# Will this change to a Trainium2 kernel pass its check?

The kernel runs 3 model parts in a row (ditl, santa, persimmon) on the 8 cores of one Trainium2 chip. It is written with Tile and Bass and kept as a source tree under src/, which a build step joins into one file. The check builds it, runs it in the instruction-level simulator with the race detector on, and compares the outputs with a reference. The source before the change passes.

## The change

~~~diff
--- a/src/common/stream.py
+++ b/src/common/stream.py
@@ -1,5 +1,7 @@
 from concourse import mybir
 DEPTH = 12
+PACE = 3
+CHUNK = 2
 class Stream:
     def __init__(self, env):
         self.env, self.turn, self.gate = env, 0, None
@@ -7,11 +9,18 @@
     def wait_for(self, name):
         self.gate = name
     def load(self, tile, *parts, engine=None):
+        self._section(tile, parts, engine or self.env.nc.sync, len(parts))
+    def paced(self, tile, source):
+        cuts = [slice(k, k + CHUNK) for k in range(0, tile.shape[1], CHUNK)]
+        self._section(tile, [(tile[:, k, :], source[:, k, :]) for k in cuts], self.env.nc.sync, PACE)
+    def _section(self, tile, parts, engine, pace):
         env, sem = self.env, self.sems[self.turn % DEPTH]
         self.turn += 1
         with env.tc.tile_critical(name=f"load{self.turn}", done={(sem, 16 * len(parts)): [tile[:]]}) as section:
-            for out, source in parts:
-                (engine or env.nc.sync).dma_start(out=out, in_=source).then_inc(sem, 16)
+            for i, (out, source) in enumerate(parts):
+                if i >= pace:
+                    engine.wait_ge(sem, 16 * (i - pace + 1))
+                engine.dma_start(out=out, in_=source).then_inc(sem, 16)
         if self.gate is not None:
             wait = mybir.DependencyInfo(mybir.DependencyClass.Sync, mybir.DependencyReason.DATA)
             env.tc.add_manual_dep(section, self.gate, wait, reason="a load held back for an exchange")
--- a/src/ditl/run.py
+++ b/src/ditl/run.py
@@ -75,7 +75,7 @@
 def attention(p, name):
     if name == "a":
         p.env.traffic.go_on()
-        held = {2: ("d.attn.a",), 3: ("d.attn.b",)}
+        held = {1: ("d.attn.a",), 2: ("d.attn.b",), 3: ("d.h.a",)}
         p.env.loom.chain("fold.q", fold.queries(p.env, p.s_columns, held), after=("d.begun", 6), eager=2.0)
     p.env.loom.until("d.attn.a" if name == "a" else "d.attn")
 def output(p, name):
@@ -103,7 +103,7 @@
         loom.until("d.out.c", "d.up.a", "fold.kv")
 def plan_mlp(p):
     env, loom, wide = p.env, p.env.loom, p.roles["wide"]
-    for i in range(4):
+    for i in (0, 1):
         s_load.output_weight(env, i)
     for name in "bc":
         loom.later(f"d.up.{name}", d_mlp.up(env, wide, p.plain if name == "b" else p.line, p.d[name]), after=(f"d.h.{name}", 8))
--- a/src/santa/attend.py
+++ b/src/santa/attend.py
@@ -9,7 +9,7 @@
 def begin(env, loom, roles, slots, pool, g):
     q, k, names = lambda: env[f"s_q_{g.name}"], lambda: env["s_k"], marks(g)
     v = lambda kt: env[f"s_kv_in_{GROUPS[kt // 3].name}"][:, kt % 3, 1, :]
-    before = ["d.fin.b", *marks(GROUPS[0]), "s.half.a"] if g.name == "b" else ["d.fin.a"]
+    before = ["d.fin.b", *marks(GROUPS[0]), "s.product.a"] if g.name == "b" else ["d.fin.a"]
     roles = roles | {"scores": roles[f"scores_{g.name}"]}
     for i, name in enumerate(names):
         at, t = divmod(i, HALVES)
--- a/src/santa/load.py
+++ b/src/santa/load.py
@@ -10,5 +10,5 @@
 def weight(env, name):
     env.stream.columns(env.take(f"s_{name}"), _by_k(env, name))
 def output_weight(env, i):
-    env.stream.columns(env.take(f"s_w_o{i}"), _by_k(env, "w_o")[:, :, 512 * i : 512 * i + 512])
+    env.stream.paced(env.take(f"s_w_o{i}"), _by_k(env, "w_o")[:, :, 512 * i : 512 * i + 512])
 
--- a/src/santa/out.py
+++ b/src/santa/out.py
@@ -15,8 +15,6 @@
         for m in range(first, first + 8):
             pair = lambda k: (env[f"s_w_o{m // 4}"][:, k, m % 4 * P : (m % 4 + 1) * P], mixed[:, k, :])
             yield from accumulating(env, ps[:, m - first, :], K, pair, g.own)
-        if first == 0:
-            yield f"s.half.{g.name}"
         out = x[:, first : first + 8, :]
         env.loom.side("dve", 1.1)
         env.nc.vector.tensor_add(rounded[:, first : first + 8, :], ps[:], out)
--- a/src/santa/plan.py
+++ b/src/santa/plan.py
@@ -10,7 +10,7 @@
     ("s_wq_own0", (P, 512), BF16, "d.attn.a", "d.attn.b", 152864),
     ("s_wq_own1", (P, 512), BF16, "d.attn.a", "d.attn.b", 149792),
     ("s_wq_own2", (P, 512), BF16, "d.attn.a", "d.attn.b", 180352),
-    ("s_wq_own3", (P, 512), BF16, "d.attn.a", "d.out.b", 162272),
+    ("s_wq_own3", (P, 512), BF16, "d.attn.a", "d.out.c", 162272),
     ("s_bq_own", (P, 2), F32, "d.out.a", "d.out.c", 194880),
     ("s_bq", (P, 8, 2), F32, "d.attn.a", "d.fin.b", 194816),
     ("s_wq0", (P, 8, 512), BF16, "d.attn.a", "d.fin.b", 49152),
@@ -22,8 +22,8 @@
     ("s_bias", (P, 2), F32, "d.out.b", "d.fin.b", 82176),
     ("s_w_o0", (P, 16, 512), BF16, "d.attn.a", "s.attn.b", 0),
     ("s_w_o1", (P, 16, 512), BF16, "d.attn.a", "s.attn.b", 16384),
-    ("s_w_o2", (P, 16, 512), BF16, "d.down.a", "s.attn.b", 32768),
-    ("s_w_o3", (P, 16, 512), BF16, "d.down.a", "s.attn.b", 154112),
+    ("s_w_o2", (P, 16, 512), BF16, "d.fin.b", "s.attn.b", 32768),
+    ("s_w_o3", (P, 16, 512), BF16, "d.fin.b", "s.attn.b", 154112),
     ("s_w_up", (P, 16, 1024), BF16, "s.out.a", "s.up.b", 121344),
     ("s_w_down", (P, 8, 2048), BF16, "s.up.a", "p.out", 0),
     ("s_k", (P, 768), BF16, "d.fin.a", "s.out.a", 179872),
--- a/src/santa/run.py
+++ b/src/santa/run.py
@@ -18,6 +18,10 @@
 def _enter(p, name):
     env, pool, s, banks = p.env, p.pool, p.s[name], p.roles["chain" if name == "a" else "spare"]
     yield from d_mlp.finish(env, banks, pool, p.d[name])
+    if name == "b":
+        env.stream.wait_for(env.live["d_finished_b"])
+        for i in (2, 3):
+            s_load.output_weight(env, i)
     yield from project.normalize(env, banks, pool, s)
     if name == "a":
         yield ("fold.kv", 0)
~~~

## Review

The change adds a paced load with waits on a stream semaphore, moves two output weights to a later load, changes plan spans and a gate marker. What does the whole of src/common/stream.py say about the semaphores, their clearing and the engine that issues the loads?

~~~text
$ cat -n src/common/stream.py | sed -n '1,40p'
1	from concourse import mybir
2	DEPTH = 12
3	class Stream:
4	    def __init__(self, env):
5	        self.env, self.turn, self.gate = env, 0, None
6	        self.sems = [env.tc.alloc_semaphore(f"load{i}") for i in range(DEPTH)]
7	    def wait_for(self, name):
8	        self.gate = name
9	    def load(self, tile, *parts, engine=None):
10	        env, sem = self.env, self.sems[self.turn % DEPTH]
11	        self.turn += 1
12	        with env.tc.tile_critical(name=f"load{self.turn}", done={(sem, 16 * len(parts)): [tile[:]]}) as section:
13	            for out, source in parts:
14	                (engine or env.nc.sync).dma_start(out=out, in_=source).then_inc(sem, 16)
15	        if self.gate is not None:
16	            wait = mybir.DependencyInfo(mybir.DependencyClass.Sync, mybir.DependencyReason.DATA)
17	            env.tc.add_manual_dep(section, self.gate, wait, reason="a load held back for an exchange")
18	            self.gate = None
19	    def columns(self, tile, source, width=512, cuts=None):
20	        width = min(width, tile.shape[2])
21	        cuts = cuts or range(0, tile.shape[2], width)
22	        self.load(tile, *((tile[:, :, c : c + width], source[:, :, c : c + width]) for c in cuts))
~~~

Lines 9 to 14 count each load with 16 per part on one of 12 semaphores and show no clear. Hazard one: a mid-section wait of 16 with three transfers in flight may be met by different increments. What do the docs say about such races and about transfer order on a queue?

~~~text
$ grep -rnE '[Ss]emaphore race|race detector|in order|out of order|wait_ge|ambiguous|different increments|FIFO|tile_critical' docs
(library or docs, not printed)
~~~

The lines printed did not answer it, since pages on engines, traces and collectives filled them; docs/SKILL.md line 168 names programming-models/02-tile.md as the page on critical sections. Which lines in the programming-models pages speak of semaphore races, partial waits on transfers and section counts?

~~~text
$ grep -rnE '[Ss]emaphore.{0,30}rac|rac(e|y|es).{0,60}(semaphore|wait)|partial|same queue|[Cc]ritical section|tile_critical.*done|done=|reset|absolute' docs/programming-models
grep: docs/programming-models: No such file or directory
~~~

The question stays open, because that folder does not exist at docs/programming-models. The engine pages stand under docs/trainium-docs. Which lines of the pages there named programming-models speak of semaphore races, partial waits on transfers and section counts?

~~~text
$ grep -rnE '[Ss]emaphore.{0,30}rac(e|y)|rac(e|y|es).{0,60}(semaphore|wait)|partial (wait|sum|count)|same queue|several DMAs|in flight|done=|counts from|from zero|lower wait|earlier wait' docs/trainium-docs/programming-models
(library or docs, not printed)
~~~

The grep pointed to docs/trainium-docs/programming-models/02-tile.md lines 118, 135 and 147 to 172: ordering a section's instructions against each other is left to the kernel, and done counts start at the section's entry. What do those lines say about waits that the body itself makes on a done semaphore?

~~~text
$ cat -n docs/trainium-docs/programming-models/02-tile.md | sed -n '118,174p'
(library or docs, not printed)
~~~

Lines 147 and 157 close the stale-count question: for a semaphore listed in done=, a constant wait_ge of the body is raised by the count at entry, and this core's increments are held until the preceding section on it has reached its count. The open part: does the detector refuse a wait of 16 that any of three transfers can meet? Where does lib say?

~~~text
$ grep -rnE '[Ss]emaphore.?[Rr]ace|sem_race|[Rr]ace.{0,50}semaphore|unordered increment|increments? .{0,60}(unordered|not ordered|any order|ambiguous)|same (DMA )?queue.{0,80}order|DMAs?.{0,60}(in|out of) order' lib/concourse
(library or docs, not printed)
~~~

The grep pointed to lib/concourse/race_detector.pyi line 42, where SemaphoreRace is declared, and gave no rule yet. What do lines 1 to 80 of that stub say of a wait that several unordered increments can meet, and of transfers on one queue?

~~~text
$ cat -n lib/concourse/race_detector.pyi | sed -n '1,80p'
(library or docs, not printed)
~~~

Stub lines 1 to 80 declare SemaphoreRace without its rule, so that hazard stays open. Further hazards: a marker s.product.a that may not exist, a missing live entry d_finished_b, a held load that blocks the queue, and shared bytes in the plan. Which src lines set or use these names?

~~~text
$ grep -rnE 'wait_ge|s\.product|s\.half|\.live|d_finished|wait_for|output_weight|held|s_w_o|wq_own3|s\.out\.|d\.fin|\.take\(|p\.h\.|d\.h\.' src
src/ditl/first.py:9:    env.live["pid"] = pid = nc.gpsimd.partition_id()
src/ditl/first.py:11:    nc.gpsimd.tensor_copy(env.take("d_pick")[:], mine)
src/ditl/first.py:23:    env.nc.vector.memset(env.take("d_eps")[:], EPS)
src/ditl/first.py:28:                env.take(f"d_xn_{g.name}")
src/ditl/first.py:39:    pick, held = env["d_pick"], []
src/ditl/first.py:47:        held.append(ps)
src/ditl/first.py:49:    xf = env.take("d_xf")
src/ditl/first.py:50:    for i, ps in enumerate(held):
src/ditl/mlp.py:10:    env.take(f"d_hid_{g.name}")
src/ditl/mlp.py:19:    env.take(f"d_part_{g.name}")
src/ditl/mlp.py:28:    n, x, y = g.own, env["d_xf"][:, :, g.mine], env.take(f"d_y_{g.name}")
src/ditl/mlp.py:32:    env.live[f"d_finished_{g.name}"] = modulation.add_gated(env, y[:], x, ps[:].rearrange("p (k t) -> p k t", k=K), n, 5)
src/ditl/mlp.py:35:    rows, every = env.take(f"d_yrows{i % 2}")[: g.own, :], f"d_every{i}"
src/ditl/plan.py:46:    ("d_y_a", (P, 8, 48), BF16, "d.fin.a", "s.up.a", 201312),
src/ditl/plan.py:49:    ("d_hid_b", (P, 4, 384), BF16, "d.down.a", "d.fin.a", 170496),
src/ditl/plan.py:51:    ("d_parts_b", (P, 8, 8, 48), BF16, "d.out.b", "d.fin.b", 129824),
src/ditl/plan.py:52:    ("d_y_b", (P, 8, 48), BF16, "d.fin.b", "s.up.a", 77824),
src/ditl/plan.py:56:    ("d_h_b", (P, 8, 8, 48), BF16, "d.attn.a", "d.fin.a", 143648),
src/ditl/plan.py:62:    ("d_part_c", (P, 8, 8, 32), BF16, "d.down.a", "d.fin.b", 182176),
src/ditl/plan.py:64:    ("d_y_c", (P, 8, 32), BF16, "d.fin.b", "s.up.b", 78592),
src/ditl/plan.py:67:    ("d_every0", (P, 3, 1024), BF16, "s.out.b", "s.up.b", 114688),
src/ditl/plan.py:68:    ("d_every1", (P, 3, 1024), BF16, "s.out.b", "s.up.b", 32768),
src/ditl/plan.py:69:    ("d_every2", (P, 2, 1024), BF16, "s.out.b", "s.down.5", 46080),
src/ditl/run.py:21:    env.take("d_h1")
src/ditl/run.py:58:    bias, w = env.take("d_bias"), env["d_w_qkv"]
src/ditl/run.py:70:    env.take("mask_qk")
src/ditl/run.py:78:        held = {2: ("d.attn.a",), 3: ("d.attn.b",)}
src/ditl/run.py:79:        p.env.loom.chain("fold.q", fold.queries(p.env, p.s_columns, held), after=("d.begun", 6), eager=2.0)
src/ditl/run.py:94:        loom.later("d.up.a", d_mlp.up(env, roles["wide"], p.plain, p.d["a"]), after=("d.h.a", 8))
src/ditl/run.py:101:        probe = env.nc.gpsimd.tensor_copy(env.take("d_probe")[:], env["d_h_a"][:1, 0, 0, :1])
src/ditl/run.py:102:        env.stream.wait_for(probe.ins.name)
src/ditl/run.py:107:        s_load.output_weight(env, i)
src/ditl/run.py:109:        loom.later(f"d.up.{name}", d_mlp.up(env, wide, p.plain if name == "b" else p.line, p.d[name]), after=(f"d.h.{name}", 8))
src/ditl/attend.py:12:        env.take(name)
src/ditl/attend.py:20:    env.nc.scalar.activation(env.take("d_v_bias")[:], env["ident"][:], ACT.Copy, scale=env["d_bias"][:, 2:3])
src/ditl/load.py:6:        x = env.take(f"d_x{j}")
src/ditl/load.py:9:    cond = env.take("d_cond")
src/ditl/load.py:12:    env.nc.sync.dma_start(out=env.take("d_b_mod")[:], in_=env.ins["ditl_b_mod"].rearrange("(m p) -> m p", p=P))
src/ditl/load.py:14:    env.stream.columns(env.take("d_w_mod"), _by_k(env, "w_mod"), 768)
src/ditl/load.py:16:    w = env.take("d_w_qkv")
(208 lines in all)
~~~

src/ditl/mlp.py line 32 sets live d_finished_b, and src/ditl/run.py lines 94 and 109 use marker d.h.; the list was cut before src/santa. Who yields and awaits the s. markers, who uses the weights and the plan bytes, and who waits on raw semaphores, in src/santa?

~~~text
$ grep -rnE 'wait_ge|s\.product|s\.half|\.live|finish|wait_for|output_weight|s_w_o|154112|, 32768\)|, 49152\)|, 16[0-9]{4}\)|, 15[0-9]{4}\)|def |until\(|before|yield f?"' src/santa
src/santa/mlp.py:7:def _part(j):
src/santa/mlp.py:9:def up(env, banks, line, g, first):
src/santa/mlp.py:14:        def evacuate():
src/santa/mlp.py:19:def down(env, banks, j):
src/santa/mlp.py:37:def finish(env, banks, j):
src/santa/mlp.py:47:def write(env, banks, i, first, n):
src/santa/project.py:9:def normalize(env, banks, pool, g):
src/santa/project.py:12:def residual(env, columns, g):
src/santa/project.py:18:def keys_and_values(env, banks, g):
src/santa/project.py:29:def place_keys(env, banks, g, marks):
src/santa/project.py:39:    env.live[f"s_placed_{g.name}"] = placed.ins.name
src/santa/project.py:40:def bias_diagonals(env):
src/santa/project.py:44:def queries(env, banks, g):
src/santa/plan.py:10:    ("s_wq_own0", (P, 512), BF16, "d.attn.a", "d.attn.b", 152864),
src/santa/plan.py:13:    ("s_wq_own3", (P, 512), BF16, "d.attn.a", "d.out.b", 162272),
src/santa/plan.py:16:    ("s_wq0", (P, 8, 512), BF16, "d.attn.a", "d.fin.b", 49152),
src/santa/plan.py:20:    ("s_w_kv", (P, 16, 256), BF16, "d.mod", "d.out.c", 32768),
src/santa/plan.py:23:    ("s_w_o0", (P, 16, 512), BF16, "d.attn.a", "s.attn.b", 0),
src/santa/plan.py:24:    ("s_w_o1", (P, 16, 512), BF16, "d.attn.a", "s.attn.b", 16384),
src/santa/plan.py:25:    ("s_w_o2", (P, 16, 512), BF16, "d.down.a", "s.attn.b", 32768),
src/santa/plan.py:26:    ("s_w_o3", (P, 16, 512), BF16, "d.down.a", "s.attn.b", 154112),
src/santa/plan.py:41:    ("s_yrows0", (48, 2048), BF16, "p.attn", "s.down.2", 157184),
src/santa/plan.py:67:    ("s_every_2", (P, 1, 2048), BF16, "p.attn", "end", 32768),
src/santa/plan.py:68:    ("s_foldq", (P, 2, 256), F32, "d.attn.a", "d.attn.b", 150816),
src/santa/plan.py:81:def regions():
src/santa/fold.py:11:def vectors(env, columns):
src/santa/fold.py:13:def _raw(env, k, m):
src/santa/fold.py:17:def _through(env, banks, lo, hi):
src/santa/fold.py:24:def query_bias_own(env, banks):
src/santa/fold.py:31:def _fold(env, columns, k, one, lo, hi):
src/santa/fold.py:38:def _fold_beside(env, columns, k, one, lo, hi):
src/santa/fold.py:45:def queries(env, columns, after):
src/santa/fold.py:55:def keys_and_values(env, banks, columns):
src/santa/fold.py:64:def weight(env, k, m):
src/santa/fold.py:67:def query_bias(env, columns):
src/santa/run.py:18:def _enter(p, name):
src/santa/run.py:20:    yield from d_mlp.finish(env, banks, pool, p.d[name])
src/santa/run.py:27:    yield f"s.kv.{name}"
src/santa/run.py:30:def enter(p, name):
src/santa/run.py:36:        loom.until("d.down.b")
(81 lines in all)
~~~

src/santa lines printed so far show no raw wait and cut off before out.py, so s.product.a stays open; src/santa/plan.py line 13 frees s_wq_own3 and needs fold.py. The heaviest open hazard is the wait of 16 with three transfers in flight. Do the programming pages give completion order?

~~~text
$ grep -rnE 'SemaphoreRace|intermediate|16 \*|out.of.order|complet(e|ion).{0,40}order|any order|unordered|one queue|FIFO|mixed? of|each of the 16|increments? (of|from) (two|several|different)|rotate|outstanding' docs/trainium-docs/programming-models
(library or docs, not printed)
~~~

The programming pages matched no rule on completion order, so the partial wait stays open on that side. Still open too: the marker s.product.a, the own weights' lifetimes under the changed fold.queries gates, and precedents of a raw wait. Where does src yield, gate or use these?

~~~text
$ grep -rnE 'wait_ge|wait_inc|s\.product|s\.half|after\.get|after\[|in after|wq_own|foldq|before|last_use|def regions|def until|def add_gated|ps = .*banks|then_inc|s_w_o\{' src
src/ditl/first.py:32:                before, rows, moments, rstd = last
src/ditl/first.py:33:                env.nc.vector.tensor_scalar(rows, env[f"d_x{before}"][:], moments[:, 0:1], rstd[:], ALU.subtract, ALU.mult)
src/ditl/first.py:34:                ps = rows_to_columns(env, banks, rows, P, K)
src/ditl/first.py:35:                env.nc.scalar.copy(env["d_h1"][:, :, before * P : (before + 1) * P], ps[:])
src/ditl/first.py:41:        ps = banks[k // 4].next([P, 4, MINE])
src/ditl/mlp.py:30:    ps = add_blocks(env, banks, f"d_parts_{g.name}", K * n)
src/ditl/mlp.py:36:    ps = columns_to_rows(env, banks, lambda c: y[:, c, :], g.own, K)
src/ditl/plan.py:82:def regions():
src/ditl/attend.py:33:        h, w, ps = env["d_h1"], env["d_w_qkv"], ps if j % 4 else banks.next([P, 4, P])
src/ditl/out.py:14:    ps = few_tokens(env, banks, lambda k, m: w[:, k, m * P : (m + 1) * P], K, K, lambda k: mixed[:, k, :], n)
src/ditl/modulation.py:18:    ps = banks.next([P, 8], BF16)
src/ditl/modulation.py:30:    ps = banks.next([6, P])
src/ditl/modulation.py:38:    ps = banks.next([P, 48])
src/ditl/modulation.py:46:    ps = banks.next([P, m_tiles])
src/ditl/modulation.py:54:def add_gated_bias(env, pool, x, n, s, biases, engine=None):
src/ditl/modulation.py:59:def add_gated(env, out, x, ps, n, s, rounded=None):
src/schedule.py:18:def regions():
src/common/flip.py:4:    ps = banks.next([P, blocks, n], BF16)
src/common/flip.py:9:    ps = banks.next([n, blocks * P], BF16)
src/common/pace.py:61:        before, self.pe = self.pe, start + us
src/common/pace.py:86:        self.pe = before
src/common/norm.py:22:    ps = banks.next([P, n])
src/common/line.py:17:            last.then_inc(filled, 1)
src/common/line.py:18:            getattr(env.nc, engine).wait_ge(filled, 1)
src/common/line.py:19:            evacuate().then_inc(emptied, 1)
src/common/warm.py:5:        ps = banks.next([P, P])
src/common/loom.py:107:    def until(self, *marks):
src/common/stream.py:14:                (engine or env.nc.sync).dma_start(out=out, in_=source).then_inc(sem, 16)
src/common/consts.py:32:def regions():
src/common/linear.py:25:        ps = banks.next([P, cols])
src/common/linear.py:29:    ps = banks.next([P, m_tiles, n])
src/common/attention.py:63:        ps = banks.next([P, cols])
src/common/attention.py:74:    ps = banks.next([P, len(u.tiles), cfg.width + 1])
src/common/attention.py:161:        ps = banks.next([1, n * P])
src/common/exchange.py:31:        self.handle.wait_inc(arrived, inc, acquire=[dst[:]])
src/common/exchange.py:58:            traffic.handle.wait_inc(arrived, total, acquire=[dst[:]])
src/santa/mlp.py:23:        ps = banks.next([P, 4, P])
src/santa/mlp.py:43:        ps = add_blocks(env, banks, f"s_parts_{j}{part}", (hi - lo) * OWN)
src/santa/mlp.py:51:        ps = columns_to_rows(env, banks, lambda c: y[:, 8 * half + c, :], own, 8)
src/santa/project.py:22:    ps = banks.next([g.own, 2, P])
(70 lines in all)
~~~

Those lines show no existing partial wait on a load semaphore: src/common/line.py line 18 waits for a single increment. They were cut before santa/out.py, so s.product.a and the fold gates stay open. Does lib state whether transfers on one queue complete in order, or when a wait is rejected?

~~~text
$ grep -rnE 'complet\w* (in|out of) (issue |program |queue |any )?order|(finish|land|arrive)\w* (in|out of|in any) order|FIFO order|race detector (rejects|reports|cannot|treats|orders|flags)|it cannot|wait_ge.{0,60}(DMA|in flight|race|16 \*)|16 \* \(|DMAs? (on|of|in) (one|the same|a) (queue|ring)|intermediate (value|count)|partial (wait|count|value)' lib/concourse
(library or docs, not printed)
~~~

The last result showed nothing on completion order, because its pattern was malformed, so that rule was not read. Open as well: where s.product.a is yielded, the fold.queries gates against the plan spans, and the bytes at 32768 and 154112. Which result does the check give for the changed kernel?

## Verdict

1. The change sends output weights through paced: parts of two k rows, and from the fourth part on a wait_ge on the load semaphore with PACE 3. Weight 2 moves behind d_finished_b, the spans of weights 2 and 3 shift, and gates change in fold.queries and santa/attend.py.
2. Before, stream.py lines 12 to 14 issued the parts without a wait inside the section, and the done value was the total, 16 times the parts.
3. Now s_w_o0 has 16 rows, so 16 / 2 = 8 parts. Ahead of the fourth, the queue waits for the count at entry plus 16 * (3 - 3 + 1) = 16 while three transfers, each worth 16, are in flight on one semaphore. No line read orders their completions, so any of the three may likely meet that wait.
4. Stale counts are closed for a semaphore listed in done=: by 02-tile.md lines 147 and 157 a constant wait_ge of the body is rebased to the count at entry, and this core's increments are held for the preceding section.
5. The live entry d_finished_b is set at src/ditl/mlp.py line 32, in the finish that runs ahead of the new gate.
6. Open: the detector's rule (race_detector.pyi declares SemaphoreRace without it); where s.product.a is yielded; the fold gates against the span of s_wq_own2, which ends at d.attn.b while its gate likely becomes d.attn.b; tenants of 32768 and 154112; a held load blocking the sync queue.
7. The partial wait weighs most: likely a semaphore race.

Forecast: semaphore race.

## The check

~~~text
tile_stack_ditl_santa_persimmon.py: 46 modules, 2327 lines
E   concourse.bass_interp.WorkerRaceCondition: Worker process crashed during simulation: 2 (exit code 1), 4 (exit code 1), 5 (exit code 1), 6 (exit code 1), 7 (exit code 1)
E   Worker 2 raised bass_rust.SemaphoreRace: SP (I-2110) waits for semaphore $116 load3 >= 32, which can be met by SP (I-2106) (incremented it to 32) and also by SP (I-2108) (incremented it to 64): on hardware the wait may pass after either.
E   (The other workers' errors are in this exception's `raised`, and on stderr.)
1 failed
~~~

## Finding the cause

The check raised SemaphoreRace on load3: SP waits for 32, which the increments to 32 and to 64 can both meet. That confirms the partial wait. Open: whether other workers raised the same on another semaphore. What do the errors in check.log name?

~~~text
$ grep -rnE 'Race|waits for|raised|Error|warn|stream\.py|I-21(0[0-9]|1[0-9])' check.log
30:bass_rust.SemaphoreRace: SP (I-2110) waits for semaphore $116 load3 >= 32, which can be met by SP (I-2106) (incremented it to 32) and also by SP (I-2108) (incremented it to 64): on hardware the wait may pass after either.
44:bass_rust.SemaphoreRace: SP (I-2110) waits for semaphore $116 load3 >= 32, which can be met by SP (I-2106) (incremented it to 32) and also by SP (I-2108) (incremented it to 64): on hardware the wait may pass after either.
58:bass_rust.SemaphoreRace: SP (I-2110) waits for semaphore $116 load3 >= 32, which can be met by SP (I-2106) (incremented it to 32) and also by SP (I-2108) (incremented it to 64): on hardware the wait may pass after either.
72:bass_rust.SemaphoreRace: SP (I-2110) waits for semaphore $116 load3 >= 32, which can be met by SP (I-2106) (incremented it to 32) and also by SP (I-2108) (incremented it to 64): on hardware the wait may pass after either.
86:bass_rust.SemaphoreRace: SP (I-2110) waits for semaphore $116 load3 >= 32, which can be met by SP (I-2106) (incremented it to 32) and also by SP (I-2108) (incremented it to 64): on hardware the wait may pass after either.
100:E   concourse.bass_interp.WorkerRaceCondition: Worker process crashed during simulation: 2 (exit code 1), 4 (exit code 1), 5 (exit code 1), 6 (exit code 1), 7 (exit code 1)
101:E   Worker 2 raised bass_rust.SemaphoreRace: SP (I-2110) waits for semaphore $116 load3 >= 32, which can be met by SP (I-2106) (incremented it to 32) and also by SP (I-2108) (incremented it to 64): on hardware the wait may pass after either.
102:E   (The other workers' errors are in this exception's `raised`, and on stderr.)
~~~

The message names I-2106, I-2108 and I-2110 on SP. Still open from the review are the gates of fold.queries against the spans of the own weights. What do lines 1 to 70 of src/santa/fold.py read, and behind which gates?

~~~text
$ cat -n src/santa/fold.py | sed -n '1,70p'
1	from src.common import exchange
2	from src.common.env import ACT, ALU
3	from src.common.geometry import P
4	from src.common.loom import ACT as ON_ACT
5	from src.common.loom import DVE as ON_DVE
6	from src.common.loom import PE, Wait
7	from src.common.loom import POOL as ON_POOL
8	from src.santa.config import HALF, K, MINE_Q, PIECES, SCALE
9	OWN = MINE_Q * P
10	TWO = HALF // PIECES * OWN
11	def vectors(env, columns):
12	    env.nc.vector.tensor_copy(env.take("s_vec_bf")[:], columns.of(env, "santa_b_a"))
13	def _raw(env, k, m):
14	    if m < MINE_Q:
15	        return env["s_w_q"][:, k, m * P : (m + 1) * P]
16	    return env["s_w_kv"][:, k, (m - MINE_Q) * P : (m - MINE_Q + 1) * P]
17	def _through(env, banks, lo, hi):
18	    ps = banks.next([P, hi - lo])
19	    for m in range(lo, hi):
20	        for k in range(K):
21	            rhs = env["s_vec_bf"][:, k : k + 1]
22	            env.nc.tensor.matmul(ps[:, m - lo : m - lo + 1], lhsT=_raw(env, k, m), rhs=rhs, start=k == 0, stop=k == K - 1)
23	    return ps
24	def query_bias_own(env, banks):
25	    own = env.take("s_bq_own")
26	    yield PE(K * MINE_Q * 0.026)
27	    ps = _through(env, banks, 0, MINE_Q)
28	    yield ON_DVE(0.2)
29	    env.nc.vector.tensor_copy(own[:], ps[:])
30	    exchange.gather(env, "s_bq", own[:], "R p f -> S p R f")
31	def _fold(env, columns, k, one, lo, hi):
32	    nc, gain, t = env.nc, columns.of(env, "santa_g_a"), env.take(f"s_foldk{k % 2}")
33	    yield ON_ACT(0.4)
34	    nc.scalar.activation(t[:], hi, ACT.Copy, scale=gain[:, k + HALF : k + HALF + 1])
35	    yield ON_DVE(0.42)
36	    nc.vector.scalar_tensor_tensor(one, lo, gain[:, k : k + 1], t[:], ALU.mult, ALU.add)
37	    yield Wait(0.2)
38	def _fold_beside(env, columns, k, one, lo, hi):
39	    pool, gain, t = env.nc.gpsimd, columns.of(env, "santa_g_a"), env.take("s_foldq")
40	    yield ON_POOL(1.7)
41	    for i, part in enumerate((lo, hi)):
42	        at = k + HALF * i
43	        pool.tensor_mul(t[:, i, :], part, gain[:, at : at + 1].to_broadcast([P, OWN]))
44	    pool.tensor_add(one, t[:, 0, :], t[:, 1, :])
45	def queries(env, columns, after):
46	    tiles = [env.take(f"s_wq_own{i}") for i in range(PIECES)]
47	    for k in range(HALF):
48	        raw, (i, at) = env["s_w_q"], divmod(k * OWN, TWO)
49	        yield from _fold_beside(env, columns, k, tiles[i][:, at : at + OWN], raw[:, k, :], raw[:, k + HALF, :])
50	        if at + OWN == TWO:
51	            for mark in after.get(i, ()):
52	                yield (mark, 0)
53	            yield ON_POOL(0.0)
54	            exchange.gather(env, f"s_wq{i}", tiles[i][:], "R p f -> S p R f")
55	def keys_and_values(env, banks, columns):
56	    out, first = env.take("s_bias"), columns.at["santa_b_k"][0]
57	    yield PE(K * 2 * 0.026)
58	    ps = _through(env, banks, MINE_Q, MINE_Q + 2)
59	    yield ON_DVE(0.2)
60	    env.nc.vector.tensor_add(out[:], ps[:], env["s_cols"][:, first : first + 2])
61	    one, raw = env.take("s_wkv"), env["s_w_kv"]
62	    for k in range(HALF):
63	        yield from _fold(env, columns, k, one[:, k, :], raw[:, k, :], raw[:, k + HALF, :])
64	def weight(env, k, m):
65	    i, at = divmod(k * OWN, TWO)
66	    return env[f"s_wq{i}"][:, m // MINE_Q, at + m % MINE_Q * P : at + (m % MINE_Q + 1) * P]
67	def query_bias(env, columns):
68	    out, apart = env.take("s_b_q"), lambda ap: ap.rearrange("p (r m) -> p r m", m=MINE_Q)
69	    env.nc.vector.tensor_add(apart(out[:]), env["s_bq"][:], apart(columns.of(env, "santa_b_q")))
70	    env.nc.vector.tensor_scalar(out[:], out[:], SCALE, None, ALU.mult)
~~~

check.log lines 30 to 101 show that each printed worker raised the same SemaphoreRace on load3. src/santa/fold.py lines 51 to 54 place the gate between the fold and its gather. Open for a cure with one semaphore per transfer in flight: which src lines allocate semaphores or use the stream's list?

~~~text
$ grep -rnE 'alloc_semaphore|\.sems|DEPTH|PACE|\.turn|_section|stream\.(load|paced)|done=' src
src/ditl/load.py:7:        env.stream.load(x, (x[:], env.ins["ditl_x"][j * P : (j + 1) * P, :]), engine=engine)
src/ditl/load.py:17:    env.stream.load(w, *((w[:, :, i, :], _by_k(env, f"w_{x}")) for i, x in enumerate("qkv")))
src/common/line.py:5:        self.env, self.name, self.turn = env, name, 0
src/common/line.py:6:        self.filled = [env.tc.alloc_semaphore(f"{name}_filled{i}") for i in range(RING)]
src/common/line.py:7:        self.emptied = {e: [env.tc.alloc_semaphore(f"{name}_{e}{i}") for i in range(RING)] for e in ("scalar", "vector")}
src/common/line.py:10:        filled, emptied = self.filled[self.turn % RING], self.emptied[engine][self.turn % RING]
src/common/line.py:11:        self.turn += 1
src/common/line.py:13:        with env.tc.tile_critical(name=self.name, done=done) as self.section:
src/common/arena.py:53:        self.arena, self.firsts, self.name, self.turn = arena, firsts, name, 0
src/common/arena.py:55:        first = self.firsts[self.turn % len(self.firsts)]
src/common/arena.py:56:        self.turn += 1
src/common/arena.py:60:        self.arena, self.names, self.turn = arena, names, 0
src/common/arena.py:62:        r = self.arena.regions[self.names[self.turn % len(self.names)]]
src/common/arena.py:64:        self.turn += 1
src/common/stream.py:2:DEPTH = 12
src/common/stream.py:3:PACE = 3
src/common/stream.py:7:        self.env, self.turn, self.gate = env, 0, None
src/common/stream.py:8:        self.sems = [env.tc.alloc_semaphore(f"load{i}") for i in range(DEPTH)]
src/common/stream.py:12:        self._section(tile, parts, engine or self.env.nc.sync, len(parts))
src/common/stream.py:15:        self._section(tile, [(tile[:, k, :], source[:, k, :]) for k in cuts], self.env.nc.sync, PACE)
src/common/stream.py:16:    def _section(self, tile, parts, engine, pace):
src/common/stream.py:17:        env, sem = self.env, self.sems[self.turn % DEPTH]
src/common/stream.py:18:        self.turn += 1
src/common/stream.py:19:        with env.tc.tile_critical(name=f"load{self.turn}", done={(sem, 16 * len(parts)): [tile[:]]}) as section:
src/common/exchange.py:24:        self.open = dict(zip(tiles, zip(tiles.values(), self.handle.sems)))
src/common/rowwise.py:41:    if u.turned:
src/common/rowwise.py:42:        yield (u.turned, 0)
src/santa/load.py:6:    env.stream.load(w, (w[:], _by_k(env, "w_q")))
src/santa/load.py:9:    env.stream.load(w, (w[:, :, :P], _by_k(env, "w_k")), (w[:, :, P:], _by_k(env, "w_v")))
src/santa/load.py:13:    env.stream.paced(env.take(f"s_w_o{i}"), _by_k(env, "w_o")[:, :, 512 * i : 512 * i + 512])
src/persimmon/run.py:17:    p_rows.turn(env, p.pool)
src/persimmon/load.py:12:        env.stream.load(tile, (tile[:].rearrange("s b c (h e) -> s b (c h) e", h=2), _cache(env, "k_past", c)))
src/persimmon/load.py:15:    env.stream.load(tile, *((tile[:, CHUNK * c : CHUNK * (c + 1), :, :], _cache(env, "v_past", c)) for c in range(SEQS // CHUNK)))
src/persimmon/load.py:19:    env.stream.load(w, *((w[:, :, i, :], by_k(x)) for i, x in enumerate("qkv")))
~~~

The lines show that src/common/stream.py line 8 allocates the loads' semaphores and line 17 gives one of them to each section, whichever method calls it. That is the shared count behind the message. Does a semaphore for each of the three transfers in flight cure the race?

The message names SP instruction I-2110, which waits for load3 >= 32, and two SP increments that can meet it: I-2106 (to 32) and I-2108 (to 64). src/common/stream.py line 17 gives a whole section one semaphore, and the change's line engine.wait_ge(sem, 16 * (i - pace + 1)) waits for a partial count on it while up to three transfers, each adding 16, are unfinished. The count does not say which transfer has finished. The code of an ordinary load puts no wait inside the section, and its done value is the total. The cure gives each of the PACE transfers in flight its own semaphore: part i waits for part i - 3 on the same semaphore, where no other transfer is then in flight, and done lists each total.

~~~diff
--- a/src/common/stream.py
+++ b/src/common/stream.py
@@ -6,20 +6,23 @@
     def __init__(self, env):
         self.env, self.turn, self.gate = env, 0, None
         self.sems = [env.tc.alloc_semaphore(f"load{i}") for i in range(DEPTH)]
+        self.lanes = [env.tc.alloc_semaphore(f"lane{i}") for i in range(PACE)]
     def wait_for(self, name):
         self.gate = name
     def load(self, tile, *parts, engine=None):
-        self._section(tile, parts, engine or self.env.nc.sync, len(parts))
+        self._section(tile, parts, engine or self.env.nc.sync, [self.sems[self.turn % DEPTH]], len(parts))
     def paced(self, tile, source):
         cuts = [slice(k, k + CHUNK) for k in range(0, tile.shape[1], CHUNK)]
-        self._section(tile, [(tile[:, k, :], source[:, k, :]) for k in cuts], self.env.nc.sync, PACE)
-    def _section(self, tile, parts, engine, pace):
-        env, sem = self.env, self.sems[self.turn % DEPTH]
+        self._section(tile, [(tile[:, k, :], source[:, k, :]) for k in cuts], self.env.nc.sync, self.lanes, PACE)
+    def _section(self, tile, parts, engine, sems, pace):
+        env, lanes = self.env, len(sems)
         self.turn += 1
-        with env.tc.tile_critical(name=f"load{self.turn}", done={(sem, 16 * len(parts)): [tile[:]]}) as section:
+        done = {(sem, 16 * len(parts[j::lanes])): [tile[:]] for j, sem in enumerate(sems)}
+        with env.tc.tile_critical(name=f"load{self.turn}", done=done) as section:
             for i, (out, source) in enumerate(parts):
+                sem = sems[i % lanes]
                 if i >= pace:
-                    engine.wait_ge(sem, 16 * (i - pace + 1))
+                    engine.wait_ge(sem, 16 * (i // lanes))
                 engine.dma_start(out=out, in_=source).then_inc(sem, 16)
         if self.gate is not None:
             wait = mybir.DependencyInfo(mybir.DependencyClass.Sync, mybir.DependencyReason.DATA)
~~~

The build likely accepts the three added semaphores, and the SemaphoreRace on the output weight loads should be gone, since each wait then has one transfer that can meet it. The kernel likely passes the comparison; the changed gates and spans outside the stream remain the less certain part.

~~~text
tile_stack_ditl_santa_persimmon.py: 46 modules, 2330 lines
Relative error of output 0 in the simulator: 2.257e-03
Relative error of output 1 in the simulator: 4.540e-03
Relative error of output 2 in the simulator: 5.140e-03
1 passed
~~~

The fix was run again with one part left out at a time (lines of the changed kernel):
- src/common/stream.py:9: needed; without it: E   AttributeError: 'common_stream__Stream' object has no attribute 'lanes'
- src/common/stream.py:12: needed; without it: E   TypeError: common_stream__Stream._section() missing 1 required positional argument: 'pace'
- src/common/stream.py:15: needed; without it: E   TypeError: common_stream__Stream._section() takes 5 positional arguments but 6 were given
- src/common/stream.py:19: needed; without it: E   UnboundLocalError: cannot access local variable 'sem' where it is not associated with a value
- src/common/stream.py:21: needed; without it: E   NameError: name 'sem' is not defined
- src/common/stream.py:22: needed; without it: E   concourse.bass_interp.DeadlockException: Deadlock detected!

## Why

In the changed src/common/stream.py, paced put all parts of an output weight load on one semaphore, and from the fourth part on SP waited for a partial count on it. Up to three transfers, each adding 16, could then be unfinished. The check raised SemaphoreRace: SP instruction I-2110 waits for load3 >= 32, which I-2106 (to 32) and I-2108 (to 64) can both meet. The patch, in that file alone, gave paced three lane semaphores; from the fourth part on, each part waits on its own lane for the part three places earlier. That run passed, with the changed gates and spans left in place. In these runs, a partial count on a load semaphore shared by unfinished transfers failed, while loads waited for by their total, and paced parts on separate lanes, held.

Read before the verdict: src/common/stream.py:1-40, docs/trainium-docs/programming-models/02-tile.md:118-174, lib/concourse/race_detector.pyi:1-80.
